# Will this change to a Trainium2 kernel pass its check?

The kernel runs 3 model parts in a row (bertl, olmo1, exaone) on the 8 cores of one Trainium2 chip. It is written with Tile and Bass and kept as a source tree under src/, which a build step joins into one file. The check builds it, runs it in the instruction-level simulator with the race detector on, and compares the outputs with a reference. The source before the change passes.

## The change

~~~diff
--- a/src/bertl/config.py
+++ b/src/bertl/config.py
@@ -5,4 +5,5 @@
 GROUPS = (("A", A), ("B", B))
 VECTORS = ("b_o", "b_down", "g_a", "b_a", "g_m", "b_m")
 SPREAD = VECTORS[2:]
+CHUNKS = {"A": ("A0", "A1"), "B": ("B0",)}
 
--- a/src/bertl/ffn.py
+++ b/src/bertl/ffn.py
@@ -1,21 +1,25 @@
-from src.bertl.config import A, B
+from src.bertl.config import A, B, CHUNKS
 from src.common.base import ACT, P
 from src.common.order import end
 def up(k, name):
     nc, t, g = k.nc, k.t, A if name == "A" else B
     made, done = k.pe[0], k.ac[0]
-    xg, hid, n = t[f"b_xg{name}"], t[f"b_hid{name}"], 8 * g.tok
+    hid, n, blocks = t[f"b_hid{name}"], 8 * g.tok, g.width // P
+    tiles = [[(q * blocks + b, f"b_xg{chunk}", (b % 2) * P + q * g.tok) for b in range(2 * i, 2 * i + 2) for q in range(g.parts)] for i, chunk in enumerate(CHUNKS[name])]
+    order = [(j, x) for x in tiles[0] for j in range(4)] if len(tiles) > 1 else []
+    order += [(j, x) for j in range(4) for x in tiles[-1]]
+    left = [8] * 4
     with k.section(f"b_up{name}") as ends:
-        for j in range(4):
-            bank = k.bank[j]
-            for kt in range(8):
-                q, b = divmod(kt, g.width // P)
-                at = b * P + q * g.tok
-                ins = nc.tensor.matmul(bank[:, 0:n], t["b_wup"][:, kt, j::4], xg[:, :, at : at + g.tok], start=kt == 0, stop=kt == 7)
-            made.up(ins)
-            nc.scalar.wait_ge(made.sem, j + 1)
-            done.up(nc.scalar.activation(hid[:, j, :], bank[:, 0:n], ACT.Gelu_apprx_tanh, bias=t["b_bup"][:, j : j + 1], scale=1.0))
-        end(ends, made, xg, t["b_wup"])
+        for i, (j, (kt, xg, at)) in enumerate(order):
+            ins = nc.tensor.matmul(k.bank[j][:, 0:n], t["b_wup"][:, kt, j::4], t[xg][:, :, at : at + g.tok], start=left[j] == 8, stop=left[j] == 1)
+            left[j] -= 1
+            if name == "A" and not i:
+                k.pe[1].up(ins)
+            if not left[j]:
+                made.up(ins)
+                nc.scalar.wait_ge(made.sem, j + 1)
+                done.up(nc.scalar.activation(hid[:, j, :], k.bank[j][:, 0:n], ACT.Gelu_apprx_tanh, bias=t["b_bup"][:, j : j + 1], scale=1.0))
+        end(ends, made, *(t[f"b_xg{chunk}"] for chunk in CHUNKS[name]), t["b_wup"])
         end(ends, done, hid, t["b_bup"], *k.bank[0:4])
 def down(k, name):
     nc, t, g = k.nc, k.t, A if name == "A" else B
--- a/src/bertl/out.py
+++ b/src/bertl/out.py
@@ -1,4 +1,4 @@
-from src.bertl.config import EPS, GROUPS, VECTORS
+from src.bertl.config import CHUNKS, EPS, GROUPS, VECTORS
 from src.common import rows, vectors
 from src.common.order import end
 BANKS = {"A": (0, 1, 2), "B": (3, 4, 5)}
@@ -33,8 +33,11 @@
         rowz = bank[:, 0 : g.width]
         mean, rstd = rows.stats(k, rowz, g, tmp[:], sbank, EPS)
         rows.apply(k, x1[:], rowz, mean, rstd, t[f"b_g_a{name}"][:], t[f"b_b_a{name}"][:], z[:])
-        rows.flip(k, t[f"b_x1t{name}"][:], x1[:], fbank, g.width)
-        end(ends, ve, z, x1, tmp, t[f"b_x1t{name}"], bank, sbank, fbank, t[f"b_g_a{name}"], t[f"b_b_a{name}"], t["eps5"])
+        outs = [t[f"b_x1t{n}"] for n in CHUNKS[name]]
+        rows.flip(k, outs, x1[:], fbank, g.width)
+        for i, out in enumerate(reversed(outs)):
+            end(ends, ve, out, at=ve.n - i)
+        end(ends, ve, z, x1, tmp, bank, sbank, fbank, t[f"b_g_a{name}"], t[f"b_b_a{name}"], t["eps5"])
         end(ends, pe, t["ident"], t[g.mean])
         end(ends, k.po[2], t["half"])
 
--- a/src/bertl/plan.py
+++ b/src/bertl/plan.py
@@ -25,13 +25,13 @@
         size = g.width * 2
         rows += [
             (f"b_z{n}", (195 if a else 197) * KB, (P, g.width), F32, "b_out", "b_close"),
-            (f"b_xg{n}", (51 if a else 59) * KB, (P, 8, g.width), BF, "b_out", "b_down"),
             (f"b_hid{n}", (63 if a else 67) * KB, (P, 4, 8 * g.tok), BF, "b_up", "b_down"),
             (f"b_x1{n}", 93 * KB + (0 if a else 1024), (P, g.width), BF, "b_out", "b_close"),
-            (f"b_x1t{n}", 94 * KB + (512 if a else 1536), (P, g.width), BF, "b_out", "b_up"),
             (f"b_st{n}", 98 * KB + (0 if a else 64), (P, 12), F32, "b_out", "b_close"),
             (f"b_y0{n}", 204 * KB + (0 if a else 1024), (P, g.width), BF, "b_close", "o_out"),
         ]
+    for i, n in enumerate(("A0", "A1", "B0")):
+        rows += [(f"b_x1t{n}", 94 * KB + 512 * (i + 1), (P, 256), BF, "b_out", "b_up"), (f"b_xg{n}", (51 + 4 * i) * KB, (P, 8, 256), BF, "b_out", "b_down")]
     for i, (n, g) in enumerate(GROUPS):
         rows += [(f"b_yp{n}", (69 + 8 * i) * KB, (P, 8, 8 * g.tok), BF, "b_down", "b_close")]
         rows += [(f"b_yg{n}", (81 + 8 * i) * KB, (P, 8, 8 * g.tok), BF, "b_down", "b_close")]
--- a/src/common/rows.py
+++ b/src/common/rows.py
@@ -35,14 +35,15 @@
         ve.up(nc.vector.tensor_scalar(out, scratch, rstd, None, ALU.mult))
     else:
         ve.up(nc.vector.scalar_tensor_tensor(out, scratch, rstd, bias, ALU.mult, ALU.add))
-def flip(k, out, src, bank, width):
+def flip(k, outs, src, bank, width):
     nc, t, ve, pe = k.nc, k.t, k.ve[3], k.pe[3]
-    n = width // 128
+    n = width // 128 // len(outs)
     to = bank[:].bitcast(src.dtype)
-    nc.tensor.wait_ge(ve.sem, ve.n)
-    for b in range(n):
-        ins = nc.tensor.transpose(to[:, b * 128 : b * 128 + 128], src[:, b * 128 : b * 128 + 128], t["ident"][:])
-    pe.up(ins)
-    nc.vector.wait_ge(pe.sem, pe.n)
-    ve.up(nc.vector.tensor_copy(out, to[:, 0 : n * 128]))
+    after(nc.tensor, ve)
+    for i, out in enumerate(outs):
+        for b in range(i * n, i * n + n):
+            ins = nc.tensor.transpose(to[:, b * 128 : b * 128 + 128], src[:, b * 128 : b * 128 + 128], t["ident"][:])
+        pe.up(ins)
+        after(nc.vector, pe)
+        ve.up(nc.vector.tensor_copy(out[:], to[:, i * n * 128 : (i + 1) * n * 128]))
 
--- a/src/exaone/attend.py
+++ b/src/exaone/attend.py
@@ -23,6 +23,8 @@
     best, total, new, inv = (sm[:, i : i + 1] for i in range(4))
     both, last = [k.bank[6], k.bank[7]], k.bank[4]
     with k.section("e_scores") as ends:
+        ac.up(nc.scalar.activation(t["junk"][:], t["half"][:], ACT.Exp))
+        end(ends, ac, t["junk"], t["half"])
         for b in range(B):
             for par in range(2):
                 e = slice(par * 64, par * 64 + 64)
--- a/src/olmo1/enter.py
+++ b/src/olmo1/enter.py
@@ -10,8 +10,9 @@
         mean, rstd = rows.stats(k, y[:], ENTRY, t["o_st0"][:], k.bank[2], EPS)
         after(nc.vector, k.po[2])
         ve.up(nc.vector.tensor_scalar(n0[:], y[:], mean, rstd, ALU.subtract, ALU.mult))
-        rows.flip(k, t["o_nt"][:], n0[:], k.bank[5], 512)
-        end(ends, ve, y, n0, t["o_nt"], t["o_st0"], k.bank[2], k.bank[5], t["eps6"])
+        rows.flip(k, [t["o_nt0"], t["o_nt1"]], n0[:], k.bank[5], 512)
+        end(ends, ve, t["o_nt0"], at=ve.n - 1)
+        end(ends, ve, y, n0, t["o_nt1"], t["o_st0"], k.bank[2], k.bank[5], t["eps6"])
         end(ends, pe, t["ident"], t["mean2"])
         end(ends, k.po[2], t["half"])
 def residual(k):
--- a/src/olmo1/ffn.py
+++ b/src/olmo1/ffn.py
@@ -1,31 +1,32 @@
 from src.common.base import ACT, ALU, P
 from src.common.order import after, end
+TILES = [[(4 * q + 2 * c + b, b * P + q * 32) for q in range(4) for b in range(2)] for c in range(2)]
+def step(k, name, n, j, bank, chunk, i):
+    kt, at = TILES[chunk][i]
+    w = k.t[f"o_w{n}{kt // 2}"][:, kt % 2, j * P : (j + 1) * P]
+    return k.nc.tensor.matmul(bank[:, 0:256], w, k.t[f"o_hg{name}{chunk}"][:, :, at : at + 32], start=not chunk and not i, stop=bool(chunk) and i == 7)
 def project(k, name, n, j, bank):
-    for kt in range(16):
-        q, b = divmod(kt, 4)
-        at = b * P + q * 32
-        ins = k.nc.tensor.matmul(bank[:, 0:256], k.t[f"o_w{n}{kt // 2}"][:, kt % 2, j * P : (j + 1) * P], k.t[f"o_hg{name}"][:, :, at : at + 32], start=kt == 0, stop=kt == 15)
+    for chunk in range(2):
+        for i in range(8):
+            ins = step(k, name, n, j, bank, chunk, i)
     return ins
-def several(k, name, n, blocks, banks, made):
-    first = None
-    for kt in range(16):
-        q, b = divmod(kt, 4)
-        at = b * P + q * 32
-        for j, bank in zip(blocks, banks):
-            ins = k.nc.tensor.matmul(bank[:, 0:256], k.t[f"o_w{n}{kt // 2}"][:, kt % 2, j * P : (j + 1) * P], k.t[f"o_hg{name}"][:, :, at : at + 32], start=kt == 0, stop=kt == 15)
-            first = first or ins
-            if kt == 15:
-                made.up(ins)
-    return first
 def gates_first(k, name):
     nc, t = k.nc, k.t
     made, acted, done = k.pe[0], k.ac[0], k.ve[0]
     with k.section(f"o_gates{name}") as ends:
-        k.pe[1].up(several(k, name, "g", range(4), k.bank[0:4], made))
+        for i in range(8):
+            for j in range(4):
+                ins = step(k, name, "g", j, k.bank[j], 0, i)
+                if not i and not j:
+                    k.pe[1].up(ins)
         for j in range(8):
             if j >= 4:
                 nc.tensor.wait_ge(acted.sem, j - 3)
                 made.up(project(k, name, "g", j, k.bank[j % 4]))
+            else:
+                for i in range(8):
+                    ins = step(k, name, "g", j, k.bank[j], 1, i)
+                made.up(ins)
             nc.scalar.wait_ge(made.sem, j + 1)
             acted.up(nc.scalar.activation(t["o_sgA"][:, j, :], k.bank[j % 4][:, 0:256], ACT.Silu))
         end(ends, made, *(t[f"o_wg{i}"] for i in range(8)))
@@ -35,13 +36,13 @@
             nc.vector.wait_ge(made.sem, j + 9)
             nc.vector.wait_ge(acted.sem, j + 1)
             done.up(nc.vector.tensor_tensor(t["o_hid"][:, j, :], k.bank[j % 4][:, 0:256], t["o_sgA"][:, j, :], ALU.mult))
-        end(ends, made, t[f"o_hg{name}"], *(t[f"o_wu{i}"] for i in range(8)))
+        end(ends, made, t[f"o_hg{name}0"], t[f"o_hg{name}1"], *(t[f"o_wu{i}"] for i in range(8)))
         end(ends, done, t["o_sgA"], t["o_hid"], *k.bank[0:4])
 def gate_up(k, name, lo, hi):
     nc, t = k.nc, k.t
     made = {"g": k.pe[0], "u": k.pe[1]}
     acted, done = k.ac[0], k.ve[0]
-    hg, hid, sg = t[f"o_hg{name}"], t["o_hid"], t["o_sg"]
+    hid, sg = t["o_hid"], t["o_sg"]
     with k.section(f"o_up{name}{lo}") as ends:
         used = set()
         for u in range(lo, hi):
@@ -62,7 +63,7 @@
                     after(nc.vector, acted)
                 done.up(nc.vector.tensor_tensor(hid[:, j, :], bank[:, 0:256], sg[:, j % 2, :], ALU.mult))
         last = made["gu"[(hi - 1) % 2]]
-        end(ends, last, hg)
+        end(ends, last, t[f"o_hg{name}0"], t[f"o_hg{name}1"])
         for n in {n for n, _ in used}:
             end(ends, made[n], *(t[f"o_w{n}{i}"] for i in range(8)))
             end(ends, acted if n == "g" else done, sg, *(k.bank[b] for m, b in used if m == n))
--- a/src/olmo1/loads.py
+++ b/src/olmo1/loads.py
@@ -12,11 +12,11 @@
 def output(k, lo, hi, gate=None):
     wo = k.ins["olmo1_w_o"]
     k.stream.feed(f"o_wo{lo}", [(k.t[f"o_wo{i}"], [(k.t[f"o_wo{i}"][:], wo[i * P : (i + 1) * P, :])]) for i in range(lo, hi)], gate=gate, piece=512)
-def hidden(k, n, lo, hi, gate=None, piece=2048):
+def hidden(k, n, which, gate=None, piece=2048):
     src = k.ins["olmo1_w_gate" if n == "g" else "olmo1_w_up"]
-    tiles = [k.t[f"o_w{n}{i}"] for i in range(lo, hi)]
-    parts = [[(x[:, j, :], src[(2 * i + j) * P : (2 * i + j + 1) * P, :]) for j in range(2)] for i, x in zip(range(lo, hi), tiles)]
-    k.stream.feed(f"o_w{n}{lo}", list(zip(tiles, parts)), gate=gate, piece=piece)
+    tiles = [k.t[f"o_w{n}{i}"] for i in which]
+    parts = [[(x[:, j, :], src[(2 * i + j) * P : (2 * i + j + 1) * P, :]) for j in range(2)] for i, x in zip(which, tiles)]
+    k.stream.feed(f"o_w{n}{which[0]}", list(zip(tiles, parts)), gate=gate, piece=piece)
 def gain(k):
     k.stream.feed("o_vec", [(k.t["o_vec"], [(k.t["o_vec"][:], k.ins["olmo1_g_m"][:].rearrange("(q c) -> q c", q=G.parts))])])
 def down(k, gate=None):
--- a/src/olmo1/out.py
+++ b/src/olmo1/out.py
@@ -30,8 +30,9 @@
         rows.apply(k, h2[:], bank[:], mean, rstd, t["o_gm"][:], None, t["o_u"][:])
         after(nc.scalar, ve)
         kept.up(nc.scalar.copy(x1[:], bank[:]))
-        rows.flip(k, t[f"o_ht{name}"][:], h2[:], fbank, 512)
-        end(ends, ve, h2, tmp, t[f"o_ht{name}"], sbank, fbank, t["o_u"], t["o_gm"], t["eps6"])
+        rows.flip(k, [t[f"o_ht{name}0"], t[f"o_ht{name}1"]], h2[:], fbank, 512)
+        end(ends, ve, t[f"o_ht{name}0"], at=ve.n - 1)
+        end(ends, ve, h2, tmp, t[f"o_ht{name}1"], sbank, fbank, t["o_u"], t["o_gm"], t["eps6"])
         end(ends, kept, x1, bank)
         end(ends, pe, t["ident"], t["mean4"])
         end(ends, k.po[2], t["half"])
--- a/src/olmo1/plan.py
+++ b/src/olmo1/plan.py
@@ -1,14 +1,14 @@
 from src.common.arena import KB
 from src.common.base import BF, F32, P
 def table():
-    raw = (("q", 111, "b_up", "b_close"), ("k", 139, "b_up", "b_close"), ("v", 131, "b_close", "o_enter"))
+    raw = (("q", 119, "b_up", "b_close"), ("k", 139, "b_up", "b_close"), ("v", 131, "b_close", "o_enter"))
     rows = [(f"o_raw{n}", at * KB, (P, 16, 256), BF, first, last) for n, at, first, last in raw]
     rows += [("o_wf", 163 * KB, (P, 8, 768), BF, "b_out", "o_qkv"), ("o_fold", 127 * KB, (P, 4, 256), F32, "b_out", "o_enter")]
     rows += [(f"o_cs{i}", (179 + i) * KB, (P, 4, P), BF, "start", "b_flip") for i in range(2)]
     rows += [("vecs", 181 * KB, (48, P), BF, "start", "b_flip"), ("cols", 205 * KB + 512, (P, 48), F32, "b_flip", "end")]
     rows += [("o_cst", 193 * KB, (P, 2, 512), BF, "b_flip", "o_qkv")]
-    rows += [("o_n0", 96 * KB, (P, 512), BF, "b_close", "o_enter"), ("o_nt", 97 * KB, (P, 512), BF, "b_close", "o_enter")]
-    rows += [("o_ng", 175 * KB, (P, 8, 512), BF, "o_enter", "o_qkv")]
+    rows += [("o_n0", 96 * KB, (P, 512), BF, "b_close", "o_enter"), *((f"o_nt{i}", 97 * KB + 512 * i, (P, 256), BF, "b_close", "o_enter") for i in range(2))]
+    rows += [(f"o_ng{i}", (175 + 4 * i) * KB, (P, 8, 256), BF, "o_enter", "o_qkv") for i in range(2)]
     rows += [("o_rope", 183 * KB, (P, 4, 512), BF, "o_qkv", "o_qkv")]
     rows += [(f"o_{n}{h}", (187 + 2 * h + i) * KB, (P, 512), BF, "o_qkv", "o_attend") for h in range(2) for i, n in enumerate("qk")]
     rows += [("o_v", 191 * KB, (P, 4, 256), BF, "o_qkv", "o_attend")]
@@ -17,7 +17,7 @@
     rows += [("o_mix", 198 * KB, (P, 8, 2, 64), BF, "o_attend", "o_out"), ("o_got", 200 * KB, (P, 8, 2, 64), BF, "o_attend", "o_out")]
     rows += [("o_sm", 205 * KB + 704, (P, 2, 4), F32, "o_attend", "o_attend"), ("o_inv", 205 * KB + 736, (P, 4, 2), BF, "o_attend", "o_attend")]
     rows += [("o_st0", 205 * KB + 768, (P, 12), F32, "b_close", "o_enter")]
-    rows += [(f"o_wo{i}", (99 + 4 * i) * KB, (P, 2048), BF, "b_close" if i < 3 else "o_qkv", "o_out") for i in range(16)]
+    rows += [(f"o_wo{i}", (99 + 4 * i) * KB, (P, 2048), BF, "b_up" if i < 4 else "b_close" if i < 5 else "o_qkv", "o_out") for i in range(16)]
     rows += [(f"o_wg{i}", (35 + 4 * i) * KB, (P, 2, 1024), BF, "o_qkv", "o_upB") for i in range(8)]
     rows += [(f"o_wu{i}", (67 + 4 * i) * KB, (P, 2, 1024), BF, "o_ffnA", "o_upB") for i in range(8)]
     rows += [(f"o_wd{j}", (99 + 4 * j) * KB, (P, 2048), BF, "o_ffnA", "o_downB") for j in range(8)]
@@ -30,8 +30,8 @@
             (f"o_yd{n}", (202 + i) * KB, (P, 512), BF, "o_enter", "o_out"),
             (f"o_x1{n}", (167 + 2 * i) * KB, (P, 512), F32, "o_out", "o_close" + n),
             (f"o_h2{n}", (171 + i) * KB, (P, 512), BF, "o_out", "o_out"),
-            (f"o_ht{n}", (173 + i) * KB, (P, 512), BF, "o_out", "o_ffnA"),
-            (f"o_hg{n}", (176 + 8 * i) * KB, (P, 8, 512), BF, "o_out", "o_ffnA" if n == "A" else "o_upB"),
+            *((f"o_ht{n}{c}", (173 + i) * KB + 512 * c, (P, 256), BF, "o_out", "o_ffnA") for c in range(2)),
+            *((f"o_hg{n}{c}", (176 + 8 * i + 4 * c) * KB, (P, 8, 256), BF, "o_out", "o_ffnA" if n == "A" else "o_upB") for c in range(2)),
             (f"o_st{n}", 205 * KB + 832 + 64 * i, (P, 12), F32, "o_out", "o_out"),
         ]
     rows += [("o_y1A", 164 * KB, (P, 512), BF, "o_closeA", "end"), ("o_allA", 51 * KB, (P, 8, 512), BF, "e_out", "end")]
--- a/src/olmo1/qkv.py
+++ b/src/olmo1/qkv.py
@@ -7,39 +7,43 @@
     made, swapped, valued, _ = k.pe
     raw, out_v = k.ac[0], k.ac[1]
     first, turned = k.ve[0], k.ve[1]
-    ng, wf, cst = t["o_ng"], t["o_wf"], t["o_cst"]
+    wf, cst = t["o_wf"], t["o_cst"]
     rope = t["o_rope"]
     qbank, sbank, vbank = [k.bank[i] for i in (0, 1, 4, 5)], [k.bank[i] for i in (6, 7)], [k.bank[i] for i in (2, 3)]
     with k.section("o_qkv") as ends:
-        def project(u):
+        def tiles(chunk):
+            return [(4 * q + 2 * chunk + b, b * 128 + q * 64) for b in range(2) for q in range(2)]
+        def project(u, chunk):
             h, n = TURNED[u]
             col = (0 if n == "q" else 256) + 128 * h
-            for kt in range(8):
-                q, b = divmod(kt, 4)
-                at = b * 128 + q * 64
-                ins = nc.tensor.matmul(qbank[u][:], wf[:, kt, col : col + 128], ng[:, :, at : at + 64], start=kt == 0, stop=kt == 7)
-            made.up(ins)
-        def values(i):
+            for i, (kt, at) in enumerate(tiles(chunk)):
+                ins = nc.tensor.matmul(qbank[u][:], wf[:, kt, col : col + 128], t[f"o_ng{chunk}"][:, :, at : at + 64], start=not chunk and not i, stop=bool(chunk) and i == 3)
+            return ins
+        def values(i, chunk):
             for r in range(4):
                 part = slice(r % 2 * 64, r % 2 * 64 + 64)
-                for kt in range(8):
-                    q, b = divmod(kt, 4)
-                    at = b * 128 + q * 64
-                    ins = nc.tensor.matmul(vbank[i][part, r // 2 * 256 : r // 2 * 256 + 256], ng[:, 4 * i + r, at : at + 64], wf[:, kt, 512:768], start=kt == 0, stop=kt == 7)
-            valued.up(ins)
+                for j, (kt, at) in enumerate(tiles(chunk)):
+                    first = not chunk and not j and r < 2
+                    ins = nc.tensor.matmul(vbank[i][part, r // 2 * 256 : r // 2 * 256 + 256], t[f"o_ng{chunk}"][:, 4 * i + r, at : at + 64], wf[:, kt, 512:768], start=first, stop=bool(chunk) and j == 3, skip_group_check=True)
+            return ins
         def swap(u):
             nc.tensor.wait_ge(raw.sem, u + 1)
             if u >= 2:
                 nc.tensor.wait_ge(turned.sem, u - 1)
             swapped.up(nc.tensor.matmul(sbank[u % 2][:], t["swap"][:], rope[:, u % 2, :], start=True, stop=True))
-        project(0)
-        project(1)
-        values(0)
+        k.pe[3].up(project(0, 0))
+        for u in range(1, 4):
+            project(u, 0)
+        for i in range(2):
+            values(i, 0)
+        made.up(project(0, 1))
+        made.up(project(1, 1))
+        valued.up(values(0, 1))
         swap(0)
         swap(1)
-        values(1)
-        project(2)
-        project(3)
+        valued.up(values(1, 1))
+        made.up(project(2, 1))
+        made.up(project(3, 1))
         swap(2)
         swap(3)
         k.ac[2].up(nc.scalar.activation(t["junk"][:], t["half"][:], ACT.Exp))
@@ -63,8 +67,7 @@
             k.ve[2].up(second)
             nc.vector.wait_ge(k.ve[2].sem, u + 1)
             turned.up(nc.vector.tensor_tensor(t[f"o_{n}{h}"][:], rope[:, 2, :], rope[:, 3, :], ALU.add))
-        end(ends, swapped, ng, wf, t["swap"])
-        end(ends, valued, ng, wf)
+        end(ends, swapped, t["o_ng0"], t["o_ng1"], wf, t["swap"])
         end(ends, raw, *qbank)
         end(ends, out_v, t["o_v"], *vbank)
         end(ends, turned, rope, cst, *sbank, *(t[f"o_{n}{h}"] for h, n in TURNED))
--- a/src/schedule.py
+++ b/src/schedule.py
@@ -1,6 +1,6 @@
 from src.bertl import attend as b_attend, close as b_close, ffn as b_ffn, flip as b_flip, loads as b_loads, out as b_out
 from src.bertl import plan as b_plan
-from src.bertl.config import GROUPS
+from src.bertl.config import CHUNKS, GROUPS
 from src.common import consts
 from src.common.base import BF
 from src.common.exchange import gather, meeting, scatter
@@ -36,14 +36,15 @@
         scatter(m, 0, t["b_got"][:], t["b_mix"][:])
     b_out.spread(k, ("g_a", "b_a"))
     b_out.project(k)
-    with meeting(k, [t["b_xgA"], t["b_xgB"]]) as m:
+    with meeting(k, [t[f"b_xg{c}"] for c in ("A0", "A1", "B0")]) as m:
         for i, (n, g) in enumerate(GROUPS):
             b_out.norm(k, n, g)
-            gather(m, i, t[f"b_xg{n}"][:], t[f"b_x1t{n}"][:])
+            for j, c in enumerate(CHUNKS[n]):
+                gather(m, 2 * i + j, t[f"b_xg{c}"][:], t[f"b_x1t{c}"][:])
     b_out.spread(k, ("g_m", "b_m"))
     bridge(k, 7, 16)
-    o_loads.projections(k, "qk", gate=(k.pe[0], 1))
-    e_loads.past(k, "k")
+    o_loads.projections(k, "qk", gate=(k.pe[1], 1))
+    o_loads.output(k, 0, 4)
     b_ffn.up(k, "A")
     with meeting(k, [t["b_ygA"], t["b_ygB"]]) as m:
         for i, n in enumerate("AB"):
@@ -53,11 +54,12 @@
             scatter(m, i, t[f"b_yg{n}"][:], t[f"b_yp{n}"][:])
             o_fold.run(k, "qk"[i])
     o_loads.projections(k, "v", gate=(k.pe[1], 1))
-    o_loads.output(k, 0, 3)
+    o_loads.output(k, 4, 5)
     b_close.run(k, "A")
-    with meeting(k, [t["o_ng"]]) as m:
+    with meeting(k, [t["o_ng0"], t["o_ng1"]]) as m:
         o_enter.run(k)
-        gather(m, 0, t["o_ng"][:], t["o_nt"][:])
+        for c in range(2):
+            gather(m, c, t[f"o_ng{c}"][:], t[f"o_nt{c}"][:])
     b_close.run(k, "B")
     o_enter.residual(k)
     o_fold.run(k, "v")
@@ -65,8 +67,8 @@
 def olmo1(k):
     t = k.t
     o_loads.gain(k)
-    o_loads.output(k, 3, 16, gate=(k.pe[0], 1))
-    o_loads.hidden(k, "g", 0, 4, piece=512)
+    o_loads.output(k, 5, 16, gate=(k.pe[3], 1))
+    o_loads.hidden(k, "g", (0, 2, 4, 6), piece=512)
     o_qkv.run(k)
     y0 = {n: k.nc.dram_tensor(f"y0{n}", [8, 128, g.width], BF) for n, g in GROUPS}
     with meeting(k, list(y0.values()), "first0") as m:
@@ -77,15 +79,17 @@
         scatter(m, 0, t["o_got"][:].rearrange("p r h c -> p r (h c)"), t["o_mix"][:].rearrange("p s h c -> p s (h c)"))
     o_out.spread(k)
     bridge(k, 7, 12)
+    e_loads.past(k, "k", gate=(k.pe[1], 1))
     o_out.project(k)
-    with meeting(k, [t["o_hgA"], t["o_hgB"]]) as m:
+    with meeting(k, [t[f"o_hg{n}{c}"] for n in "AB" for c in range(2)]) as m:
         for i, n in enumerate("AB"):
             o_out.norm(k, n)
-            gather(m, i, t[f"o_hg{n}"][:], t[f"o_ht{n}"][:])
+            for c in range(2):
+                gather(m, 2 * i + c, t[f"o_hg{n}{c}"][:], t[f"o_ht{n}{c}"][:])
     e_keys.run(k)
     bridge(k, 5, 6)
-    o_loads.hidden(k, "g", 4, 8, gate=(k.pe[1], 1))
-    o_loads.hidden(k, "u", 0, 8)
+    o_loads.hidden(k, "g", (1, 3, 5, 7), gate=(k.pe[1], 1))
+    o_loads.hidden(k, "u", range(8))
     o_loads.down(k)
     e_loads.queries(k)
     o_ffn.gates_first(k, "A")
@@ -101,11 +105,10 @@
         k.stores.put(k.outs[0][at : at + g.tok, col], own[part, :])
         rest = k.outs[0][at + g.tok : at + 8 * g.tok, col].rearrange("(r i) c -> r i c", i=g.tok)
         k.stores.put(rest, others[1:8, part, :])
-def send_rows(k, half=None):
+def send_rows(k, m, i, half=None):
     name, part = ("o_allA", slice(0, 128)) if half is None else (f"o_allB{half}", slice(64 * half, 64 * half + 64))
     to, src = k.t[name], o_close.target(k, "A" if half is None else "B", half)
-    with meeting(k, [to], "first_" + name) as m:
-        to_first(k, m, 0, to[:], lambda r: [(to[part, r, :], src[part, :])])
+    to_first(k, m, i, to[:], lambda r: [(to[part, r, :], src[part, :])])
 def store_rows(k, name, quarters):
     for q in quarters:
         part = slice(32 * q, 32 * q + 32)
@@ -118,7 +121,7 @@
 def group_b(k):
     t = k.t
     e_loads.small(k)
-    o_ffn.gate_up(k, "B", 0, 2)
+    o_ffn.gate_up(k, "B", 0, 4)
     o_close.run(k, "A", 0)
     o_close.run(k, "A", 1)
     with meeting(k, [t["e_xg"]], "e") as m:
@@ -126,48 +129,49 @@
         gather(m, 0, t["e_xg"][:], t["e_xs"][:])
     e_loads.past(k, "v", gate=(k.pe[0], 1))
     e_loads.tiles(k, "e_wo", "exaone_w_o")
-    o_ffn.gate_up(k, "B", 2, 5)
+    o_ffn.gate_up(k, "B", 4, 7)
     e_qkv.run(k)
-    o_ffn.gate_up(k, "B", 5, 8)
+    o_ffn.gate_up(k, "B", 7, 10)
     e_attend.turn(k)
-    o_ffn.gate_up(k, "B", 8, 9)
     e_attend.scores(k)
     e_loads.tiles(k, "e_wg", "exaone_w_gate")
     e_loads.up(k, 0, 3)
-    o_ffn.gate_up(k, "B", 9, 12)
+    o_ffn.gate_up(k, "B", 10, 14)
     e_attend.flip(k)
     e_attend.mix(k)
     e_loads.up(k, 3, 4)
-    o_ffn.gate_up(k, "B", 12, 13)
     with meeting(k, [t["e_parts0"]], "e") as m:
         e_out.partial(k, "a", "e_wo", 2, "e_mT")
         gather(m, 0, t["e_parts0"][:], t["e_part"][:])
-    o_ffn.gate_up(k, "B", 13, 16)
-    send_rows(k)
+    o_ffn.gate_up(k, "B", 14, 16)
+    with meeting(k, [t["o_allA"]], "first_A") as m:
+        send_rows(k, m, 0)
     e_loads.tiles(k, "e_wd", "exaone_w_down", gate=(k.pe[3], 1))
     store_rows(k, "A", range(4))
-    e_out.total(k, "a", "e_parts0")
-    o_ffn.down(k, "B", 0, 2)
-    e_out.add_norm(k, "a", 16)
     with meeting(k, [t["o_yg0"]]) as m:
-        o_ffn.down(k, "B", 2, 6)
-        e_ffn.run(k)
-        o_ffn.down(k, "B", 6, 8)
+        o_ffn.down(k, "B", 0, 3)
+        e_out.total(k, "a", "e_parts0")
+        o_ffn.down(k, "B", 3, 5)
+        e_out.add_norm(k, "a", 16)
+        o_ffn.down(k, "B", 5, 8)
         scatter(m, 0, t["o_yg0"][:], t["o_yp0"][:])
+    e_ffn.run(k)
+    o_ffn.down(k, "B", 8, 10)
     with meeting(k, [t["e_parts1"]], "e") as m:
         e_out.partial(k, "m", "e_wd", 4, "e_hid")
         gather(m, 0, t["e_parts1"][:], t["e_part"][:])
     with meeting(k, [t["o_yg1"]]) as m:
-        o_ffn.down(k, "B", 8, 12)
+        o_ffn.down(k, "B", 10, 14)
         o_close.run(k, "B", 0)
-        o_ffn.down(k, "B", 12, 16)
+        o_ffn.down(k, "B", 14, 16)
         scatter(m, 0, t["o_yg1"][:], t["o_yp1"][:])
-    send_rows(k, 0)
-    store_rows(k, "B", (0, 1))
-    e_out.total(k, "m", "e_parts1")
-    e_out.add_norm(k, "m", 32)
-    o_close.run(k, "B", 1)
-    send_rows(k, 1)
+    with meeting(k, [t["o_allB0"], t["o_allB1"]], "first_B") as m:
+        send_rows(k, m, 0, 0)
+        store_rows(k, "B", (0, 1))
+        e_out.total(k, "m", "e_parts1")
+        e_out.add_norm(k, "m", 32)
+        o_close.run(k, "B", 1)
+        send_rows(k, m, 1, 1)
     e_close.run(k)
     k.stores.put(k.outs[2][:, :], t["e_row"][:].rearrange("i h p c -> i (h p c)"))
     store_rows(k, "B", (2, 3))
~~~

## Review

The diff splits gathers into chunks, moves o_rawq and o_wo loads, merges meetings, and uses end(..., at=ve.n - i). What do meeting, gather and scatter in src/common/exchange.py do with an index?

~~~text
$ cat -n src/common/exchange.py | sed -n '1,80p'
1	from contextlib import contextmanager
2	from src.common.base import GROUP
3	@contextmanager
4	def meeting(k, recvs, stream=None):
5	    with k.tc.collective(replica_groups=GROUP, shared_outs=[r[:] for r in recvs], sems=len(recvs), stream=stream) as cc:
6	        yield cc
7	def scatter(cc, i, recv, send):
8	    n = cc.remote_dma_broadcast_einops(recv, send, remote_sem=cc.sems[i], rearrange="R p S f -> S p R f")
9	    cc.wait_inc(cc.sems[i], n, acquire=[recv])
10	def gather(cc, i, recv, send):
11	    n = cc.remote_dma_broadcast_einops(recv, send, remote_sem=cc.sems[i], repeat="R p f -> S p R f")
12	    cc.wait_inc(cc.sems[i], n, acquire=[recv])
13	def gather_dram(cc, i, recv, send):
14	    n = cc.remote_dma_broadcast_einops(recv, send, remote_sem=cc.sems[i], repeat="R p f -> S R p f")
15	    cc.wait_inc(cc.sems[i], n, acquire=[recv])
~~~

In exchange.py line 5 each meeting takes one semaphore per receive tile, and lines 8 to 12 index that list, so gathers 0 to 2 and 0 to 3 have their own semaphores. How does src/schedule.py order the moved calls before the change?

~~~text
$ cat -n src/schedule.py | sed -n '1,80p'
1	from src.bertl import attend as b_attend, close as b_close, ffn as b_ffn, flip as b_flip, loads as b_loads, out as b_out
2	from src.bertl import plan as b_plan
3	from src.bertl.config import GROUPS
4	from src.common import consts
5	from src.common.base import BF
6	from src.common.exchange import gather, meeting, scatter
7	from src.common.first import Stores, to_first
8	from src.common.warm import bridge
9	from src.exaone import attend as e_attend, close as e_close, ffn as e_ffn, keys as e_keys, loads as e_loads, out as e_out
10	from src.exaone import plan as e_plan, qkv as e_qkv
11	from src.olmo1 import attend as o_attend, close as o_close, enter as o_enter, ffn as o_ffn, fold as o_fold, loads as o_loads, out as o_out
12	from src.olmo1 import plan as o_plan, qkv as o_qkv, tables as o_tables
13	LIFE = ["start", "b_flip", "b_qkv", "b_attend", "b_out", "b_up", "b_down", "b_close", "o_enter", "o_qkv", "o_attend", "o_out", "e_keys"]
14	LIFE += ["o_ffnA", "o_closeA", "e_qkv", "e_attend", "e_flip", "e_mix", "o_upB", "e_out", "e_norm", "e_ffn", "o_downB", "o_closeB", "e_close", "end"]
15	def place(k, arena):
16	    for table in (consts.table("start", "end"), b_plan.table(), o_plan.table(), e_plan.table()):
17	        arena.place(table, LIFE)
18	def run(k):
19	    k.stores = Stores(k)
20	    bertl(k)
21	    olmo1(k)
22	    group_b(k)
23	def bertl(k):
24	    t = k.t
25	    b_loads.first(k)
26	    consts.make(k.nc, t)
27	    b_loads.vectors(k)
28	    o_loads.first(k)
29	    b_loads.second(k, gate=(k.pe[2], 2))
30	    bridge(k, 7, 14)
31	    b_flip.run(k)
32	    b_attend.run(k)
33	    o_tables.run(k)
34	    bridge(k, 7, 10)
35	    with meeting(k, [t["b_got"]]) as m:
36	        scatter(m, 0, t["b_got"][:], t["b_mix"][:])
37	    b_out.spread(k, ("g_a", "b_a"))
38	    b_out.project(k)
39	    with meeting(k, [t["b_xgA"], t["b_xgB"]]) as m:
40	        for i, (n, g) in enumerate(GROUPS):
41	            b_out.norm(k, n, g)
42	            gather(m, i, t[f"b_xg{n}"][:], t[f"b_x1t{n}"][:])
43	    b_out.spread(k, ("g_m", "b_m"))
44	    bridge(k, 7, 16)
45	    o_loads.projections(k, "qk", gate=(k.pe[0], 1))
46	    e_loads.past(k, "k")
47	    b_ffn.up(k, "A")
48	    with meeting(k, [t["b_ygA"], t["b_ygB"]]) as m:
49	        for i, n in enumerate("AB"):
50	            if i:
51	                b_ffn.up(k, n)
52	            b_ffn.down(k, n)
53	            scatter(m, i, t[f"b_yg{n}"][:], t[f"b_yp{n}"][:])
54	            o_fold.run(k, "qk"[i])
55	    o_loads.projections(k, "v", gate=(k.pe[1], 1))
56	    o_loads.output(k, 0, 3)
57	    b_close.run(k, "A")
58	    with meeting(k, [t["o_ng"]]) as m:
59	        o_enter.run(k)
60	        gather(m, 0, t["o_ng"][:], t["o_nt"][:])
61	    b_close.run(k, "B")
62	    o_enter.residual(k)
63	    o_fold.run(k, "v")
64	    bridge(k, 7, 16)
65	def olmo1(k):
66	    t = k.t
67	    o_loads.gain(k)
68	    o_loads.output(k, 3, 16, gate=(k.pe[0], 1))
69	    o_loads.hidden(k, "g", 0, 4, piece=512)
70	    o_qkv.run(k)
71	    y0 = {n: k.nc.dram_tensor(f"y0{n}", [8, 128, g.width], BF) for n, g in GROUPS}
72	    with meeting(k, list(y0.values()), "first0") as m:
73	        for i, n in enumerate("AB"):
74	            to_first(k, m, i, y0[n][:, :, :], lambda r: [(y0[n][r, :, :], t[f"b_y0{n}"][:])])
75	    o_attend.run(k)
76	    with meeting(k, [t["o_got"]]) as m:
77	        scatter(m, 0, t["o_got"][:].rearrange("p r h c -> p r (h c)"), t["o_mix"][:].rearrange("p s h c -> p s (h c)"))
78	    o_out.spread(k)
79	    bridge(k, 7, 12)
80	    o_out.project(k)
~~~

schedule.py gives the old order: o_loads.projections qk at line 45 gated on k.pe[0], e_loads.past k at line 46, o_loads.output at lines 56 and 68. Hazards: shifted counts in e_attend.scores after the added activation, gate counts on k.pe[1] and k.pe[3], slots of o_wo0 to o_wo4, PSUM start flags. Does scores wait on ac by absolute count?

~~~text
$ cat -n src/exaone/attend.py | sed -n '1,75p'
1	from src.common.base import ACT, ALU, BF, P, X
2	from src.common.order import after, end
3	from src.exaone.config import B
4	def turn(k):
5	    nc, t = k.nc, k.t
6	    pe, ve = k.pe[3], k.ve[3]
7	    qT, qb = t["e_qT"], t["e_qb"]
8	    with k.section("e_turn") as ends:
9	        bank = k.bank[5][:].bitcast(BF)
10	        for g in range(5):
11	            ins = nc.tensor.transpose(bank[:, g * B : (g + 1) * B], t["e_qd"][:, g, :, :].rearrange("b d e -> b (d e)"), t["ident"][0:B, 0:B])
12	        pe.up(ins)
13	        after(nc.vector, pe)
14	        ve.up(nc.vector.tensor_copy(qT[:], bank[:, 0 : 5 * B].rearrange("p (g b) -> p g b", g=5)))
15	        after(nc.vector, ve)
16	        ve.up(nc.vector.tensor_tensor(qb[:], t["eye16"][:].unsqueeze(3).to_broadcast([P, B, B, 4]), qT[:, 0:4, :].rearrange("p g b -> p b g").unsqueeze(1).to_broadcast([P, B, B, 4]), ALU.mult))
17	        end(ends, pe, t["e_qd"], t["ident"])
18	        end(ends, ve, qT, qb, t["eye16"], k.bank[5])
19	def scores(k):
20	    nc, t = k.nc, k.t
21	    pe, ve, ac = k.pe[3], k.ve[3], k.ac[3]
22	    qT, qb, p, sm = t["e_qT"], t["e_qb"], t["e_p"], t["e_sm"]
23	    best, total, new, inv = (sm[:, i : i + 1] for i in range(4))
24	    both, last = [k.bank[6], k.bank[7]], k.bank[4]
25	    with k.section("e_scores") as ends:
26	        for b in range(B):
27	            for par in range(2):
28	                e = slice(par * 64, par * 64 + 64)
29	                nc.tensor.matmul(both[par][0:64, :], qb[e, b, :, :].rearrange("p b g -> p (b g)"), t[f"e_kT{b // 4}"][e, b % 4, :], start=b == 0, stop=b == B - 1)
30	        for b in range(B):
31	            ins = nc.tensor.matmul(last[0:64, 0:1], qb[0:64, b, :, :].rearrange("p b g -> p (b g)"), qT[0:64, 4, b : b + 1], start=b == 0, stop=b == B - 1)
32	        pe.up(ins)
33	        after(nc.vector, pe)
34	        ve.up(nc.vector.tensor_reduce(best, both[0][0:64, :], X, ALU.max))
35	        ve.up(nc.vector.tensor_reduce(inv, both[1][0:64, :], X, ALU.max))
36	        after(nc.vector, ve)
37	        ve.up(nc.vector.tensor_tensor(best, best, inv, ALU.max))
38	        after(nc.vector, ve)
39	        ve.up(nc.vector.tensor_tensor(best, best, last[0:64, 0:1], ALU.max))
40	        after(nc.vector, ve)
41	        ve.up(nc.vector.tensor_scalar(best, best, -0.125, None, ALU.mult))
42	        after(nc.scalar, ve)
43	        for par in range(2):
44	            ac.up(nc.scalar.activation(p[:, par, :, :].rearrange("p c s -> p (c s)"), both[par][0:64, :], ACT.Exp, bias=best, scale=0.125, accum_out=sm[:, 4 + par : 5 + par]))
45	        ac.up(nc.scalar.activation(new, last[0:64, 0:1], ACT.Exp, bias=best, scale=0.125))
46	        after(nc.vector, ac)
47	        ve.up(nc.vector.tensor_tensor(total, sm[:, 4:5], sm[:, 5:6], ALU.add))
48	        after(nc.vector, ve)
49	        ve.up(nc.vector.tensor_tensor(total, total, new, ALU.add))
50	        after(nc.vector, ve)
51	        ve.up(nc.vector.reciprocal(inv, total))
52	        after(nc.vector, ve)
53	        ve.up(nc.vector.tensor_scalar(p[:], p[:], inv, None, ALU.mult))
54	        ve.up(nc.vector.tensor_tensor(new, new, inv, ALU.mult))
55	        after(nc.vector, ve)
56	        ve.up(nc.vector.tensor_scalar(t["e_pnm"][:], t["own16"][:], new, None, ALU.mult))
57	        end(ends, pe, qb, qT, *(t[f"e_kT{i}"] for i in range(4)))
58	        end(ends, ac, *both, last)
59	        end(ends, ve, p, sm, t["e_pnm"], t["own16"], last)
60	def flip(k):
61	    nc, t = k.nc, k.t
62	    pe, ve = k.pe[3], k.ve[3]
63	    with k.section("e_flip") as ends:
64	        past, new = k.bank[5][:].bitcast(BF), k.bank[4][:].bitcast(BF)
65	        for c in range(8):
66	            ins = nc.tensor.transpose(past[:, c * 64 : (c + 1) * 64], t["e_p"][:, c % 2, c // 2, :], t["ident"][0:64, 0:64])
67	        ins = nc.tensor.transpose(new[0:B, 0:64], t["e_pnm"][:], t["ident"][0:64, 0:64])
68	        pe.up(ins)
69	        after(nc.vector, pe)
70	        ve.up(nc.vector.tensor_copy(t["e_pT"][:], past[:, 0:512].rearrange("p (c g) -> p c g", c=8)))
71	        ve.up(nc.vector.tensor_copy(t["e_pn"][:], new[0:B, 0:64]))
72	        end(ends, pe, t["e_p"], t["e_pnm"], t["ident"])
73	        end(ends, ve, t["e_pT"], t["e_pn"], k.bank[4], k.bank[5])
74	def mix(k):
75	    nc, t = k.nc, k.t
~~~

attend.py waits through after() alone, never by a literal count, in lines 19 to 59, so the added activation likely shifts nothing; the meaning of after is still to be read. How do after and the queue gate work in src/common, and in which files do they stand?

~~~text
$ grep -rnE '^class |^def |    def |wait_ge|gate|at=|yield|tile_critical|release|sem_clear|\.n = |\.n \+= |then_inc' src/common
src/common/first.py:4:def to_first(k, cc, i, recv, sends):
src/common/first.py:16:class Stores:
src/common/first.py:17:    def __init__(self, k):
src/common/first.py:19:    def put(self, out, src):
src/common/warm.py:3:def fill(k, bank, n):
src/common/warm.py:8:def bridge(k, bank, n):
src/common/arena.py:4:class Arena:
src/common/arena.py:5:    def __init__(self, k, stack):
src/common/arena.py:10:    def place(self, table, life):
src/common/arena.py:19:def _product(shape):
src/common/stream.py:2:class Stream:
src/common/stream.py:3:    def __init__(self, k):
src/common/stream.py:6:    def feed(self, name, loads, queue=None, gate=None, piece=65536):
src/common/stream.py:11:            with self.k.tc.tile_critical(name=f"{name}{i}", done=done):
src/common/stream.py:12:                if gate and not i:
src/common/stream.py:13:                    queue.wait_ge(gate[0].sem, gate[0].past + gate[0].n + gate[1])
src/common/stream.py:18:                        queue.dma_start(out=dst, in_=src, max_dma_last_dim=piece).then_inc(sem, 16)
src/common/order.py:2:class Count:
src/common/order.py:3:    def __init__(self, tc, name):
src/common/order.py:5:    def up(self, ins, by=1):
src/common/order.py:6:        ins.then_inc(self.sem, by)
src/common/order.py:7:        self.n += by
src/common/order.py:9:class Kit:
src/common/order.py:10:    def __init__(self, tc, ins, outs):
src/common/order.py:17:    def section(self, name):
src/common/order.py:19:            c.past, c.n = c.past + c.n, 0
src/common/order.py:21:        with self.tc.tile_critical(name=name, done=done):
src/common/order.py:22:            yield ends
src/common/order.py:28:def end(ends, count, *tensors, at=None):
src/common/order.py:30:def after(engine, count):
src/common/order.py:31:    engine.wait_ge(count.sem, count.n)
src/common/rows.py:5:class Group:
src/common/rows.py:10:    def mean(self):
src/common/rows.py:12:def stats(k, z, g, tmp, bank, eps):
src/common/rows.py:29:def apply(k, out, z, mean, rstd, gain, bias, scratch):
src/common/rows.py:38:def flip(k, out, src, bank, width):
src/common/rows.py:42:    nc.tensor.wait_ge(ve.sem, ve.n)
src/common/rows.py:46:    nc.vector.wait_ge(pe.sem, pe.n)
src/common/consts.py:19:def table(first, last):
src/common/consts.py:21:def make(nc, t):
(74 lines in all)
~~~

order.py line 31 waits for the running count, so the added activation in e_scores moves both sides; stream.py line 13 makes a gate wait for past plus n plus gate[1], which for a gate given as 1 is the next increment after the feed. New hazard: past k, gated on k.pe[1], is fed before o_out.project. Does src/olmo1/out.py raise k.pe[1] in project?

~~~text
$ cat -n src/olmo1/out.py | sed -n '1,45p'
1	from src.common import rows, vectors
2	from src.common.order import after, end
3	from src.olmo1.config import EPS, G
4	BANKS = {"A": (0, 1, 2), "B": (3, 4, 7)}
5	def project(k):
6	    nc, t, made = k.nc, k.t, k.pe[0]
7	    with k.section("o_project") as ends:
8	        for name in "AB":
9	            nc.tensor.matmul(k.bank[BANKS[name][0]][:], t["ident"][:], t[f"o_yd{name}"][:], start=True, stop=False, skip_group_check=True)
10	        for name, col in (("A", 0), ("B", 32)):
11	            bank = k.bank[BANKS[name][0]]
12	            for i in range(16):
13	                h, r = divmod(i, 8)
14	                for q in range(4):
15	                    ins = nc.tensor.matmul(bank[q * 32 : q * 32 + 32, :], t["o_got"][:, r, h, col : col + 32], t[f"o_wo{2 * r + h}"][:, q * 512 : q * 512 + 512], start=False, stop=i == 15, skip_group_check=True)
16	                if not i and name == "A":
17	                    k.pe[1].up(ins)
18	            made.up(ins)
19	            end(ends, made, bank, t[f"o_yd{name}"])
20	        end(ends, made, t["o_got"], t["ident"], *(t[f"o_wo{i}"] for i in range(16)))
21	def spread(k):
22	    vectors.spread(k, "o_spread", [(k.t["o_gm"], k.t["o_vec"], k.t["o_vec"][:], G.parts)], (7,))
23	def norm(k, name):
24	    nc, t = k.nc, k.t
25	    ve, pe, kept = k.ve[3], k.pe[3], k.ac[3]
26	    bank, sbank, fbank = (k.bank[i] for i in BANKS[name])
27	    x1, h2, tmp = (t[f"o_{n}{name}"] for n in ("x1", "h2", "st"))
28	    with k.section(f"o_norm{name}") as ends:
29	        mean, rstd = rows.stats(k, bank[:], G, tmp[:], sbank, EPS)
30	        rows.apply(k, h2[:], bank[:], mean, rstd, t["o_gm"][:], None, t["o_u"][:])
31	        after(nc.scalar, ve)
32	        kept.up(nc.scalar.copy(x1[:], bank[:]))
33	        rows.flip(k, t[f"o_ht{name}"][:], h2[:], fbank, 512)
34	        end(ends, ve, h2, tmp, t[f"o_ht{name}"], sbank, fbank, t["o_u"], t["o_gm"], t["eps6"])
35	        end(ends, kept, x1, bank)
36	        end(ends, pe, t["ident"], t["mean4"])
37	        end(ends, k.po[2], t["half"])
~~~

out.py line 17 raises k.pe[1] at the fourth matmul of line 15 for group A (i = 0, q = 3), so the gate of past k has a source, which reads o_got and o_wo. Next hazard: values in qkv passes start only for r below 2. What do docs/ say that start clears in a PSUM bank, and over which partitions?

~~~text
$ grep -rnE 'start=|start flag|pending|zero region|2 ?KB|has.written|accumulat.*bank|skip_group_check' docs
(library or docs, not printed)
~~~

06-advanced-details.md line 154 and 02-psum.md line 14 say start clears the flags of a whole bank over the quadrants written, which closes the start hazard in values: r 0 and r 1 cover both halves. Open: the slots of o_wo0 to o_wo4. Which exaone tiles lie between 99 KB and 127 KB, and in which life span?

~~~text
$ cat -n src/exaone/plan.py | sed -n '1,60p'
1	from src.common.arena import KB
2	from src.common.base import BF, F32, P
3	def table():
4	    rows = [(f"e_kp{i}", (19 + 4 * i) * KB, (P, 4, 8, 64), BF, "b_up", "e_keys") for i in range(4)]
5	    rows += [(f"e_kT{i}", (3 + 4 * i) * KB, (P, 4, 512), BF, "e_keys", "e_attend") for i in range(4)]
6	    rows += [(f"e_vp{i}", (19 + 4 * i) * KB, (P, 4, 8, 64), BF, "o_ffnA", "e_mix") for i in range(4)]
7	    rows += [("e_w", 151 * KB, (P, 16, 384), BF, "o_ffnA", "e_qkv"), ("e_wo", 192 * KB, (P, 2, 2048), BF, "o_ffnA", "e_out")]
8	    rows += [("e_wg", 3 * KB, (P, 16, 512), BF, "e_flip", "e_ffn"), *((f"e_wu{i}", (151 + 4 * i if i < 3 else 19) * KB, (P, 4, 512), BF, "e_attend" if i < 3 else "o_upB", "e_ffn") for i in range(4))]
9	    rows += [("e_wd", 35 * KB, (P, 4, 2048), BF, "e_out", "e_close"), ("e_row", 67 * KB, (16, 2, P, 8), BF, "e_close", "e_close")]
10	    rows += [("e_xs", 166 * KB, (P, 256), BF, "o_closeA", "e_qkv"), ("e_xg", 176 * KB, (P, 8, 256), BF, "o_closeA", "e_qkv")]
11	    rows += [("e_gqk", 171 * KB, (16, 5, 64), BF, "o_closeA", "e_qkv"), ("e_cs", 171 * KB + 640, (16, 2, 32), BF, "o_closeA", "e_qkv")]
12	    rows += [("e_q", 180 * KB, (16, 5, 64), F32, "e_qkv", "e_qkv"), ("e_sq", 181 * KB + 256, (16, 5, 64), F32, "e_qkv", "e_qkv")]
13	    rows += [("e_qd", 182 * KB + 512, (16, 5, 2, 64), BF, "e_qkv", "e_attend"), ("e_rs", 166 * KB + 512, (16, 8), F32, "e_qkv", "e_qkv")]
14	    rows += [("e_vn", 166 * KB + 544, (16, 64), BF, "e_qkv", "e_mix"), ("e_qT", 205 * KB, (P, 5, 16), BF, "e_attend", "e_attend")]
15	    rows += [("e_qb", 200 * KB, (P, 16, 16, 4), BF, "e_attend", "e_attend"), ("e_p", 202 * KB, (64, 2, 4, P), BF, "e_attend", "e_flip")]
16	    rows += [("e_pT", 204 * KB, (P, 8, 64), BF, "e_flip", "e_mix"), ("e_sm", 166 * KB + 672, (64, 8), F32, "e_attend", "e_attend")]
17	    rows += [("e_pnm", 166 * KB + 704, (64, 16), BF, "e_attend", "e_flip"), ("e_pn", 166 * KB + 736, (16, 64), BF, "e_flip", "e_mix")]
18	    rows += [("e_mT", 166 * KB + 864, (P, 2, 16), BF, "e_mix", "e_out")]
19	    rows += [("e_x1", 172 * KB, (P, 256), F32, "e_qkv", "e_close"), ("e_x1h", 173 * KB, (P, 256), BF, "e_norm", "e_close")]
20	    rows += [("e_part", 173 * KB + 512, (P, 256), BF, "e_out", "e_close"), ("e_sq2", 174 * KB, (P, 256), F32, "e_out", "e_close")]
21	    rows += [("e_t", 175 * KB, (P, 256), F32, "e_out", "e_close"), ("e_ss", 205 * KB + 160, (P, 2, 16), F32, "e_out", "e_close")]
22	    rows += [("e_parts0", 176 * KB, (P, 8, 256), BF, "e_out", "e_norm"), ("e_parts1", 180 * KB, (P, 8, 256), BF, "e_ffn", "e_close")]
23	    rows += [("e_sg", 171 * KB + 768, (P, 4, 16), BF, "e_ffn", "e_ffn"), ("e_hid", 171 * KB + 896, (P, 4, 16), BF, "e_ffn", "e_ffn")]
24	    return rows
~~~

exaone/plan.py puts e_kp at 19 to 35 KB, and none of its rows lies in 99 to 127 KB; e_wg, e_wu and e_wd end at e_ffn or e_close. Open: the o_yg0 scatter now precedes e_ffn. Which bytes and life spans have o_yp, o_yg and the o_all tiles of the merged meeting?

~~~text
$ cat -n src/olmo1/plan.py | sed -n '4,55p'
4	    raw = (("q", 111, "b_up", "b_close"), ("k", 139, "b_up", "b_close"), ("v", 131, "b_close", "o_enter"))
5	    rows = [(f"o_raw{n}", at * KB, (P, 16, 256), BF, first, last) for n, at, first, last in raw]
6	    rows += [("o_wf", 163 * KB, (P, 8, 768), BF, "b_out", "o_qkv"), ("o_fold", 127 * KB, (P, 4, 256), F32, "b_out", "o_enter")]
7	    rows += [(f"o_cs{i}", (179 + i) * KB, (P, 4, P), BF, "start", "b_flip") for i in range(2)]
8	    rows += [("vecs", 181 * KB, (48, P), BF, "start", "b_flip"), ("cols", 205 * KB + 512, (P, 48), F32, "b_flip", "end")]
9	    rows += [("o_cst", 193 * KB, (P, 2, 512), BF, "b_flip", "o_qkv")]
10	    rows += [("o_n0", 96 * KB, (P, 512), BF, "b_close", "o_enter"), ("o_nt", 97 * KB, (P, 512), BF, "b_close", "o_enter")]
11	    rows += [("o_ng", 175 * KB, (P, 8, 512), BF, "o_enter", "o_qkv")]
12	    rows += [("o_rope", 183 * KB, (P, 4, 512), BF, "o_qkv", "o_qkv")]
13	    rows += [(f"o_{n}{h}", (187 + 2 * h + i) * KB, (P, 512), BF, "o_qkv", "o_attend") for h in range(2) for i, n in enumerate("qk")]
14	    rows += [("o_v", 191 * KB, (P, 4, 256), BF, "o_qkv", "o_attend")]
15	    rows += [("o_p", 183 * KB, (P, 2, 2, 512), BF, "o_attend", "o_attend"), ("o_pT", 163 * KB, (P, 2, 2, 512), BF, "o_attend", "o_attend")]
16	    rows += [(f"o_r{h}", (195 + h) * KB, (P, 512), BF, "o_attend", "o_attend") for h in range(2)]
17	    rows += [("o_mix", 198 * KB, (P, 8, 2, 64), BF, "o_attend", "o_out"), ("o_got", 200 * KB, (P, 8, 2, 64), BF, "o_attend", "o_out")]
18	    rows += [("o_sm", 205 * KB + 704, (P, 2, 4), F32, "o_attend", "o_attend"), ("o_inv", 205 * KB + 736, (P, 4, 2), BF, "o_attend", "o_attend")]
19	    rows += [("o_st0", 205 * KB + 768, (P, 12), F32, "b_close", "o_enter")]
20	    rows += [(f"o_wo{i}", (99 + 4 * i) * KB, (P, 2048), BF, "b_close" if i < 3 else "o_qkv", "o_out") for i in range(16)]
21	    rows += [(f"o_wg{i}", (35 + 4 * i) * KB, (P, 2, 1024), BF, "o_qkv", "o_upB") for i in range(8)]
22	    rows += [(f"o_wu{i}", (67 + 4 * i) * KB, (P, 2, 1024), BF, "o_ffnA", "o_upB") for i in range(8)]
23	    rows += [(f"o_wd{j}", (99 + 4 * j) * KB, (P, 2048), BF, "o_ffnA", "o_downB") for j in range(8)]
24	    rows += [("o_gm", 175 * KB, (P, 512), BF, "o_attend", "o_out"), ("o_vec", 197 * KB, (4, 512), BF, "o_qkv", "o_out"), ("o_hid", 131 * KB, (P, 8, 256), BF, "o_ffnA", "o_downB")]
25	    rows += [("o_u", 195 * KB, (P, 512), F32, "o_out", "o_out")]
26	    rows += [("o_sgA", 163 * KB, (P, 8, 256), BF, "o_ffnA", "o_ffnA")]
27	    rows += [("o_sg", 163 * KB, (P, 2, 256), BF, "o_closeA", "o_upB")]
28	    for i, n in enumerate("AB"):
29	        rows += [
30	            (f"o_yd{n}", (202 + i) * KB, (P, 512), BF, "o_enter", "o_out"),
31	            (f"o_x1{n}", (167 + 2 * i) * KB, (P, 512), F32, "o_out", "o_close" + n),
32	            (f"o_h2{n}", (171 + i) * KB, (P, 512), BF, "o_out", "o_out"),
33	            (f"o_ht{n}", (173 + i) * KB, (P, 512), BF, "o_out", "o_ffnA"),
34	            (f"o_hg{n}", (176 + 8 * i) * KB, (P, 8, 512), BF, "o_out", "o_ffnA" if n == "A" else "o_upB"),
35	            (f"o_st{n}", 205 * KB + 832 + 64 * i, (P, 12), F32, "o_out", "o_out"),
36	        ]
37	    rows += [("o_y1A", 164 * KB, (P, 512), BF, "o_closeA", "end"), ("o_allA", 51 * KB, (P, 8, 512), BF, "e_out", "end")]
38	    for i in range(2):
39	        rows += [(f"o_allB{i}", (59 + 16 * i) * KB, (P, 8, 512), BF, "e_out", "end")]
40	        rows += [(f"o_yp{i}", (135 + 4 * i) * KB, (P, 8, 256), BF, "o_ffnA", "o_closeB"), (f"o_yg{i}", (143 + 4 * i) * KB, (P, 8, 256), BF, "o_ffnA", "o_closeB")]
41	    return rows
~~~

olmo1/plan.py puts o_yp and o_yg at 135 to 151 KB from o_ffnA and o_allB at 59 and 75 KB from e_out, outside every exaone row from e_out on. Open: 99 to 127 KB at b_up. Which bertl tiles lie there, and until when?

~~~text
$ cat -n src/bertl/plan.py | sed -n '1,50p'
1	from src.bertl.config import GROUPS, SPREAD
2	from src.common.arena import KB
3	from src.common.base import BF, F32, P
4	def table():
5	    rows = [(f"b_x{i}", (99 + 2 * i) * KB, (P, 1024), BF, "start", "b_flip") for i in range(6)]
6	    rows += [(f"b_xt{b}", (111 + 6 * b) * KB, (P, 8, 384), BF, "b_flip", "b_attend") for b in range(2)]
7	    rows += [(f"b_w{n}", (123 + 2 * i) * KB, (P, 8, P), BF, "start", "b_attend") for i, n in enumerate("qkv")]
8	    for b in range(2):
9	        rows += [(f"b_{n}t{b}", 129 * KB + 768 * (2 * i + b), (P, 384), BF, "b_qkv", "b_attend") for i, n in enumerate("qk")]
10	        rows += [(f"b_v{b}", 132 * KB + 768 * b, (P, 3, P), BF, "b_qkv", "b_attend")]
11	        rows += [(f"b_r{b}", 145 * KB + 512 + 768 * b, (P, 384), BF, "b_attend", "b_attend")]
12	        rows += [(f"b_pT{b}", 136 * KB + 512 + 4608 * b, (P, 2, 3, 384), BF, "b_attend", "b_attend")]
13	    rows += [("b_p", 133 * KB + 512, (P, 2, 2, 384), BF, "b_attend", "b_attend"), ("b_sm", 192 * KB + 512, (P, 2, 4), F32, "b_attend", "b_attend"), ("b_inv", 192 * KB + 544, (P, 6, 2), BF, "b_attend", "b_attend")]
14	    rows += [(f"b_wo{i}", (147 + 4 * i) * KB, (P, 2, 1024), BF, "start", "b_out") for i in range(4)]
15	    for i, n in enumerate(SPREAD):
16	        rows += [(f"b_{n}A", (183 + i) * KB, (P, 512), BF, "b_attend", "b_close"), (f"b_{n}B", 187 * KB + 512 * i, (P, 256), BF, "b_attend", "b_close")]
17	    rows += [("b_vecA", 3 * KB, (2, 6, 512), BF, "start", "b_close"), ("b_vecB", 9 * KB, (4, 6, 256), BF, "start", "b_close")]
18	    rows += [("b_xo", 189 * KB, (96, 1024), BF, "start", "b_out")]
19	    rows += [(f"b_b{n}", 192 * KB + 32 * i, (P, 4 if n == "up" else 1), F32, "start", "b_down") for i, n in enumerate(("q", "k", "up"))]
20	    rows += [("b_bv", 192 * KB + 256, (P, P), BF, "start", "b_attend")]
21	    rows += [("b_mix", 199 * KB + 512, (P, 8, 96), BF, "b_attend", "b_out"), ("b_got", 201 * KB, (P, 8, 96), BF, "b_attend", "b_out")]
22	    rows += [("b_wup", 35 * KB, (P, 8, 512), BF, "start", "b_down"), ("b_wdn", 43 * KB, (P, 4, 1024), BF, "start", "b_down")]
23	    for n, g in GROUPS:
24	        a = n == "A"
25	        size = g.width * 2
26	        rows += [
27	            (f"b_z{n}", (195 if a else 197) * KB, (P, g.width), F32, "b_out", "b_close"),
28	            (f"b_xg{n}", (51 if a else 59) * KB, (P, 8, g.width), BF, "b_out", "b_down"),
29	            (f"b_hid{n}", (63 if a else 67) * KB, (P, 4, 8 * g.tok), BF, "b_up", "b_down"),
30	            (f"b_x1{n}", 93 * KB + (0 if a else 1024), (P, g.width), BF, "b_out", "b_close"),
31	            (f"b_x1t{n}", 94 * KB + (512 if a else 1536), (P, g.width), BF, "b_out", "b_up"),
32	            (f"b_st{n}", 98 * KB + (0 if a else 64), (P, 12), F32, "b_out", "b_close"),
33	            (f"b_y0{n}", 204 * KB + (0 if a else 1024), (P, g.width), BF, "b_close", "o_out"),
34	        ]
35	    for i, (n, g) in enumerate(GROUPS):
36	        rows += [(f"b_yp{n}", (69 + 8 * i) * KB, (P, 8, 8 * g.tok), BF, "b_down", "b_close")]
37	        rows += [(f"b_yg{n}", (81 + 8 * i) * KB, (P, 8, 8 * g.tok), BF, "b_down", "b_close")]
38	    return rows
~~~

bertl/plan.py closes 99 to 127 KB at b_up: b_x, b_xt and the b_w tiles end by b_attend. New hazards: gate_up now takes sections of four units and down takes odd bounds such as 3 and 5. Do bank choice, o_sg reuse and waits in src/olmo1/ffn.py allow these lengths and bounds?

~~~text
$ cat -n src/olmo1/ffn.py | sed -n '26,100p'
26	            if j >= 4:
27	                nc.tensor.wait_ge(acted.sem, j - 3)
28	                made.up(project(k, name, "g", j, k.bank[j % 4]))
29	            nc.scalar.wait_ge(made.sem, j + 1)
30	            acted.up(nc.scalar.activation(t["o_sgA"][:, j, :], k.bank[j % 4][:, 0:256], ACT.Silu))
31	        end(ends, made, *(t[f"o_wg{i}"] for i in range(8)))
32	        for j in range(8):
33	            nc.tensor.wait_ge(*((done.sem, j - 3) if j >= 4 else (acted.sem, j + 5)))
34	            made.up(project(k, name, "u", j, k.bank[j % 4]))
35	            nc.vector.wait_ge(made.sem, j + 9)
36	            nc.vector.wait_ge(acted.sem, j + 1)
37	            done.up(nc.vector.tensor_tensor(t["o_hid"][:, j, :], k.bank[j % 4][:, 0:256], t["o_sgA"][:, j, :], ALU.mult))
38	        end(ends, made, t[f"o_hg{name}"], *(t[f"o_wu{i}"] for i in range(8)))
39	        end(ends, done, t["o_sgA"], t["o_hid"], *k.bank[0:4])
40	def gate_up(k, name, lo, hi):
41	    nc, t = k.nc, k.t
42	    made = {"g": k.pe[0], "u": k.pe[1]}
43	    acted, done = k.ac[0], k.ve[0]
44	    hg, hid, sg = t[f"o_hg{name}"], t["o_hid"], t["o_sg"]
45	    with k.section(f"o_up{name}{lo}") as ends:
46	        used = set()
47	        for u in range(lo, hi):
48	            j, n = u // 2, "gu"[u % 2]
49	            bank, free = k.bank[u % 4], (acted, done)[u % 2]
50	            if u - 4 >= lo:
51	                nc.tensor.wait_ge(free.sem, free.n - 1)
52	            made[n].up(project(k, name, n, j, bank))
53	            used.add((n, u % 4))
54	            if n == "g":
55	                after(nc.scalar, made["g"])
56	                if u - 3 >= lo:
57	                    nc.scalar.wait_ge(done.sem, done.n - 1)
58	                acted.up(nc.scalar.activation(sg[:, j % 2, :], bank[:, 0:256], ACT.Silu))
59	            else:
60	                after(nc.vector, made["u"])
61	                if u > lo:
62	                    after(nc.vector, acted)
63	                done.up(nc.vector.tensor_tensor(hid[:, j, :], bank[:, 0:256], sg[:, j % 2, :], ALU.mult))
64	        last = made["gu"[(hi - 1) % 2]]
65	        end(ends, last, hg)
66	        for n in {n for n, _ in used}:
67	            end(ends, made[n], *(t[f"o_w{n}{i}"] for i in range(8)))
68	            end(ends, acted if n == "g" else done, sg, *(k.bank[b] for m, b in used if m == n))
69	        if done.n:
70	            end(ends, done, hid)
71	def down(k, name, lo, hi):
72	    nc, t = k.nc, k.t
73	    made, by_ve, by_ac = k.pe[2], k.ve[1], k.ac[1]
74	    hid, out = t["o_hid"], t[f"o_yp{lo // 8}"]
75	    to = out[:].rearrange("p s (b c) -> p s b c", c=32)
76	    with k.section(f"o_down{name}{lo}") as ends:
77	        for i, c in enumerate(range(lo, hi)):
78	            bank = k.bank[i % 4]
79	            if i >= 4:
80	                nc.tensor.wait_ge(*((by_ve if i % 2 else by_ac).sem, (i - 4) // 2 + 1))
81	            for j in range(8):
82	                ins = nc.tensor.matmul(bank[:, 0:256], t[f"o_wd{j}"][:, c * P : (c + 1) * P], hid[:, j, :], start=j == 0, stop=j == 7)
83	            made.up(ins)
84	            src = bank[:, 0:256].rearrange("p (s c) -> p s c", s=8)
85	            if i % 2:
86	                nc.vector.wait_ge(made.sem, i + 1)
87	                by_ve.up(nc.vector.tensor_copy(to[:, :, c % 8, :], src))
88	            else:
89	                nc.scalar.wait_ge(made.sem, i + 1)
90	                by_ac.up(nc.scalar.copy(to[:, :, c % 8, :], src))
91	        end(ends, made, hid, *(t[f"o_wd{j}"] for j in range(8)))
92	        n = min(hi - lo, 4)
93	        if n > 1:
94	            end(ends, by_ve, out, *(k.bank[i] for i in range(1, n, 2)))
95	        end(ends, by_ac, out, *(k.bank[i] for i in range(0, n, 2)))
~~~

ffn.py lines 48 to 63 and 77 to 90 allow it: the new sections have at most four units, so no bank returns inside one; with these bounds no o_sg half does either, and down bounds stay within lo // 8. Open: store_rows reads o_allB0 inside the first_B meeting. What do the library lines on shared_outs and acquire say?

~~~text
$ grep -rnE 'shared_outs|def collective|def wait_inc|acquire=|stream: |_stream\b' lib/concourse
(library or docs, not printed)
~~~

Those lines did not settle what shared_outs demands, so that read stays open. Last hazard: flip now lets k.nc.tensor write the second chunk into fbank while k.nc.vector may copy the first from the same bank. What do docs/ say of two engines in one PSUM bank?

~~~text
$ grep -rnE 'same (PSUM )?bank|bank (conflict|collision)|(while|concurrent|simultaneous)[^.]{0,80}bank|bank[^.]{0,80}(concurrent|simultaneous)|race detector[^.]*(PSUM|bank|byte)' docs
(library or docs, not printed)
~~~

02-psum.md line 206 answers it: the simulator's race detector guards PSUM by bank and quadrant, whatever the bytes, and two unordered engines in one raise PsumBankConflict. In the new flip, after(nc.tensor, ve) stands before the loop, so nothing orders the second transposes against the first copy. Will the check report that conflict as a data race?

## Verdict

1. The change splits the flip outputs and gathers into chunks, moves loads and merges meetings.
2. Old rows.flip: k.nc.tensor wrote all its blocks into the bank, pe.up, then k.nc.vector waited (line 46) and copied once. Write and read were ordered.
3. New flip with two outs: after(nc.tensor, ve) stands once, before the loop. Round 0 transposes, raises pe, and the vector engine copies chunk 0. Round 1 transposes into the same bank with no wait for that copy. Bytes differ, but 02-psum.md line 206 says the race detector works by bank and quadrant. 02-tile.md line 303 has Tile order two accesses to one bank of one tensor, two matmuls or PE transposes aside, yet order.py line 21 wraps the section in tile_critical, where likely the written waits alone order. b_out.norm A, o_enter and o_out.norm take this path.
4. Closed: o_wo0 to o_wo3 and o_rawq at 99 to 127 KB (bertl/plan.py lines 5 to 7 end by b_attend); the gate of past k (out.py line 17); start flags in values (06-advanced-details.md line 154); gate_up and down bounds (ffn.py lines 48 to 90, at most four units); e_scores counts (order.py line 31).
5. Open: reading o_allB0 inside the first_B meeting, and any leftover reader of a renamed tile; no line read decides either.
6. The missing wait in flip weighs most: the detector likely reports the PSUM bank conflict.

Forecast: data race.

## The check

~~~text
tile_stack_bertl_olmo1_exaone.py: 41 modules, 1628 lines
E   concourse.bass_interp.WorkerRaceCondition: Worker process crashed during simulation: 1 (exit code 1), 2 (exit code 1), 3 (exit code 1), 4 (exit code 1), 5 (exit code 1), 6 (exit code 1), 7 (exit code 1), 8 (exit code 1)
E   Worker 1 raised bass_rust.PsumBankConflict: PSUM bank conflict (core 0): DVE READ(bank2) and the earlier PE WRITE(bank2) both use PSUM bank 2, partitions 0-31, and nothing orders them: the earlier instruction is PE instruction #300 and engine DVE is only synchronized with PE instructions through #298. Two engines may not access one 2048-byte PSUM bank within the same 32-partition quadrant at the same time, reads included and whether or not their bytes overlap (here partitions 0-127 on PE and 0-127 on DVE): the bank is one single-ported RAM per partition and the hardware does not arbitrate. On trn2 the NEFF runs to completion and NRT reports TRAINIUM_NC_ERROR_TYPE_PSUM_COLLISION (NRT_EXEC_COMPLETED_WITH_ERR, code 1004), a colliding read can return corrupted data and a colliding Activation or DVE write is mostly dropped; measured for every pairing of a PE write, an Activation read or write and a DVE read or write in one block, clean across quadrants and across banks. Order the two with a semaphore wait, or put them on different banks. (neuron-cc's scheduler fences such pairs, in a 
E   Prior Instruction I-991 :  PE Matmult out=[dt.bfloat16@bank2_set+384:[[1024, 128], [1, 128]]] in=[dt.bfloat16@timed_kernel/ident_94_set:[[128, 128], [1, 128]], dt.bfloat16@timed_kernel/b_x1A_158_set+384:[[512, 128], [1, 128]]] start_tensor_calc=True stop_tensor_calc=True is_transpose=True tile_size=(128, 128) tile_position=(0, 0)  update:S[pe3]++1 layer=timed_kernel
E   Current Instruction I-989 : DVE TensorCopy wait:S[pe3]>=4 out=[dt.bfloat16@timed_kernel/b_x1tA0_166_set:[[256, 128], [1, 256]]] in=[dt.bfloat16@bank2_set:[[1024, 128], [1, 256]]]  update:S[ve3]++1 layer=timed_kernel
E   Prior WRITE AP: PhysicalAccessPattern(ap=[[1024, 128], [1, 128]], offset=384, dtype=dt.bfloat16, dynamic_ap_info=None, memref='bank2', memsetref='bank2_set', shape_register=None, bass_ap=None)
E   Current READ AP: PhysicalAccessPattern(ap=[[1024, 128], [1, 256]], offset=0, dtype=dt.bfloat16, dynamic_ap_info=None, memref='bank2', memsetref='bank2_set', shape_register=None, bass_ap=None)
E   Prior Instruction Traceback:
E     File "test_sim_stack_bertl_olmo1_exaone.py", line 1161, in test_tile_stack_bertl_olmo1_exaone
E       _rtest()
E     File "test_sim_stack_bertl_olmo1_exaone.py", line 867, in test_tile_stack_bertl_olmo1_exaone
E       _ret = tile_stack_bertl_olmo1_exaone_kernel(tc, ins, outs)
E     File "src/main.py:22, in tile_stack_bertl_olmo1_exaone_kernel
E       schedule__run(k)
E     File "src/schedule.py:20, in schedule__run
E       schedule__bertl(k)
E     File "src/schedule.py:41, in schedule__bertl
E       bertl_out__norm(k, n, g)
E     File "src/bertl/out.py:37, in bertl_out__norm
E       common_rows__flip(k, outs, x1[:], fbank, g.width)
E     File "src/common/rows.py:45, in common_rows__flip
E       ins = nc.tensor.transpose(to[:, b * 128 : b * 128 + 128], src[:, b * 128 : b * 128 + 128], t["ident"][:])
E   Current Instruction Traceback:
E     File "test_sim_stack_bertl_olmo1_exaone.py", line 1161, in test_tile_stack_bertl_olmo1_exaone
E       _rtest()
E     File "test_sim_stack_bertl_olmo1_exaone.py", line 867, in test_tile_stack_bertl_olmo1_exaone
E       _ret = tile_stack_bertl_olmo1_exaone_kernel(tc, ins, outs)
E     File "src/main.py:22, in tile_stack_bertl_olmo1_exaone_kernel
E       schedule__run(k)
E     File "src/schedule.py:20, in schedule__run
E       schedule__bertl(k)
E     File "src/schedule.py:41, in schedule__bertl
E       bertl_out__norm(k, n, g)
E     File "src/bertl/out.py:37, in bertl_out__norm
E       common_rows__flip(k, outs, x1[:], fbank, g.width)
E     File "src/common/rows.py:48, in common_rows__flip
E       ve.up(nc.vector.tensor_copy(out[:], to[:, i * n * 128 : (i + 1) * n * 128]))
E   (The other workers' errors are in this exception's `raised`, and on stderr.)
1 failed
~~~

## Finding the cause

The run answers it: the check reports PsumBankConflict on bank 2, the DVE copy of chunk A0 against PE instruction 300, a transpose at offset 384 that belongs to the second chunk. What exactly stands in the changed flip around lines 38 to 50, and is its wait for ve outside the loop?

~~~text
$ cat -n src/common/rows.py | sed -n '1,50p'
1	from dataclasses import dataclass
2	from src.common.base import ALU
3	from src.common.order import after
4	@dataclass(frozen=True)
5	class Group:
6	    tok: int
7	    parts: int
8	    width: int
9	    @property
10	    def mean(self):
11	        return f"mean{self.parts}"
12	def stats(k, z, g, tmp, bank, eps):
13	    nc, t, ve, pe, po = k.nc, k.t, k.ve[3], k.pe[3], k.po[2]
14	    st, mv, m, r = tmp[:, 0:6], tmp[:, 6:8], tmp[:, 8:10], tmp[:, 10:11]
15	    ve.up(nc.vector.bn_stats(st, z))
16	    after(nc.vector, ve)
17	    ve.up(nc.vector.bn_aggr(mv, st))
18	    after(nc.vector, ve)
19	    ve.up(nc.vector.scalar_tensor_tensor(mv[:, 1:2], mv[:, 0:1], mv[:, 0:1], mv[:, 1:2], ALU.mult, ALU.add))
20	    after(nc.tensor, ve)
21	    pe.up(nc.tensor.matmul(bank[:, 0:2], t[g.mean][:], mv, start=True, stop=True))
22	    after(nc.vector, pe)
23	    ve.up(nc.vector.tensor_tensor(m, bank[:, 0:2], t[eps][:], ALU.add))
24	    after(nc.vector, ve)
25	    ve.up(nc.vector.scalar_tensor_tensor(r, m[:, 0:1], m[:, 0:1], m[:, 1:2], ALU.mult, ALU.subtract, reverse1=True))
26	    after(nc.gpsimd, ve)
27	    po.up(nc.gpsimd.tensor_tensor(r, r, t["half"][:], ALU.pow))
28	    return m[:, 0:1], r
29	def apply(k, out, z, mean, rstd, gain, bias, scratch):
30	    nc, ve = k.nc, k.ve[3]
31	    ve.up(nc.vector.scalar_tensor_tensor(scratch, z, mean, gain, ALU.subtract, ALU.mult))
32	    after(nc.vector, ve)
33	    after(nc.vector, k.po[2])
34	    if bias is None:
35	        ve.up(nc.vector.tensor_scalar(out, scratch, rstd, None, ALU.mult))
36	    else:
37	        ve.up(nc.vector.scalar_tensor_tensor(out, scratch, rstd, bias, ALU.mult, ALU.add))
38	def flip(k, outs, src, bank, width):
39	    nc, t, ve, pe = k.nc, k.t, k.ve[3], k.pe[3]
40	    n = width // 128 // len(outs)
41	    to = bank[:].bitcast(src.dtype)
42	    after(nc.tensor, ve)
43	    for i, out in enumerate(outs):
44	        for b in range(i * n, i * n + n):
45	            ins = nc.tensor.transpose(to[:, b * 128 : b * 128 + 128], src[:, b * 128 : b * 128 + 128], t["ident"][:])
46	        pe.up(ins)
47	        after(nc.vector, pe)
48	        ve.up(nc.vector.tensor_copy(out[:], to[:, i * n * 128 : (i + 1) * n * 128]))
~~~

rows.py line 42 holds the wait for ve, outside the loop of line 43, so the lines confirm the missing order between line 48 of one round and line 45 of the next. Does moving that wait into the loop, so that each round waits for the running ve count, let the check pass?

The message names PSUM bank 2: the DVE copy I-989, waiting for pe3 >= 4, reads the first 256 columns while the PE transpose I-991, PE instruction 300, writes from column 384 on; DVE is synchronized with PE through instruction 298 alone. In rows.py the change turned flip into a loop over outs but put after(nc.tensor, ve) at line 42, before it. Round 0 transposes two blocks, raises pe and lets the copy of chunk A0 start at lines 46 to 48; round 1 transposes blocks 2 and 3 into the same bank at line 45 with no wait for that copy. The bytes differ, but the detector checks PSUM accesses by bank and quadrant. With the wait inside the loop, round 1 waits for the copy, counted in ve.

~~~diff
--- a/src/common/rows.py
+++ b/src/common/rows.py
@@ -39,8 +39,8 @@
     nc, t, ve, pe = k.nc, k.t, k.ve[3], k.pe[3]
     n = width // 128 // len(outs)
     to = bank[:].bitcast(src.dtype)
-    after(nc.tensor, ve)
     for i, out in enumerate(outs):
+        after(nc.tensor, ve)
         for b in range(i * n, i * n + n):
             ins = nc.tensor.transpose(to[:, b * 128 : b * 128 + 128], src[:, b * 128 : b * 128 + 128], t["ident"][:])
         pe.up(ins)
~~~

The PSUM conflict in flip should vanish for b_out, o_enter and o_out, because round 1 then waits for the copy of round 0. No cycle arises, since that copy waits for the transposes of round 0 alone. The check likely passes; the read of o_allB0 inside first_B is the remaining doubt.

~~~text
tile_stack_bertl_olmo1_exaone.py: 41 modules, 1628 lines
Relative error of output 0 in the simulator: 3.507e-03
Relative error of output 1 in the simulator: 6.203e-03
Relative error of output 2 in the simulator: 9.229e-03
1 passed
~~~

The fix was run again with one part left out at a time (lines of the changed kernel):
- src/common/rows.py:42: not needed, the check passes without it.
- src/common/rows.py:44: needed, the last part left.

What is left of the fix, which passes:

~~~diff
--- a/src/common/rows.py
+++ b/src/common/rows.py
@@ -41,6 +41,7 @@
     to = bank[:].bitcast(src.dtype)
     after(nc.tensor, ve)
     for i, out in enumerate(outs):
+        after(nc.tensor, ve)
         for b in range(i * n, i * n + n):
             ins = nc.tensor.transpose(to[:, b * 128 : b * 128 + 128], src[:, b * 128 : b * 128 + 128], t["ident"][:])
         pe.up(ins)
~~~

## Why

In src/common/rows.py the change made flip a loop over outs, yet left the tensor engine's wait for ve before it. For group A in b_out.norm, the vector copy to b_x1tA0 waited for pe3 >= 4, while round 1's transposes wrote the same bank from column 256 on with nothing ordering them against that copy. The run stopped with PsumBankConflict on bank 2, naming this copy and the transpose at column 384. The check passed with after(nc.tensor, ve) moved into the loop, and also with it both before and inside. The printed error does not isolate o_enter or o_out.norm.

In these runs, flip failed in b_out.norm A, where transposes followed a copy from the same bank in one call without waiting for it, and held where they waited or where no transposes followed the copy in that call.

Read before the verdict: src/common/exchange.py:1-80, src/schedule.py:1-80, src/exaone/attend.py:1-75, src/olmo1/out.py:1-45, src/exaone/plan.py:1-60, src/olmo1/plan.py:4-55, src/bertl/plan.py:1-50, src/olmo1/ffn.py:26-100.
